# Will this change to a Trainium2 kernel pass its check?

The kernel runs 3 model parts in a row (w2v, aftf, olmo1) on the 8 cores of one Trainium2 chip. It is written with Tile and Bass and kept as a source tree under src/, which a build step joins into one file. The check builds it, runs it in the instruction-level simulator with the race detector on, and compares the outputs with a reference. The source before the change passes.

## The change

~~~diff
--- a/src/schedule.py
+++ b/src/schedule.py
@@ -53,8 +53,10 @@
         gather(K, "hA_d", "hA_s")
         attend.steps(K, both, 4)
         tables.load(K, ACTF.Gelu_apprx_tanh)
-        olmo1_fold.steps(K, olmo1_fold.Fold(K, 0))
-        mlp.run(K, A, range(4), loads=aftf_load.early(K))
+        fold = olmo1_fold.Fold(K, 0)
+        olmo1_fold.steps(K, fold, 9)
+        olmo1_fold.steps(K, fold)
+        mlp.run(K, A, range(4), loads=olmo1_load.gate_up(K, "up11") + aftf_load.early(K))
         mlp.run(K, A, downs=range(4))
         scatter(K, "pA_d0", "pA_s0")
         mlp.run(K, A, downs=range(4, 8))
@@ -76,7 +78,7 @@
         tables.load(K, ACTF.Exp)
         near.flip(K)
         warm.run(K, 20)
-        mix.run(K, aftf_load.late(K) + olmo1_load.gate_up(K, "up11"))
+        mix.run(K, aftf_load.late(K))
         scatter(K, "mix2_d", "mix2_s")
         mlp.run(K, B, (0, 1))
         project.matmuls(K, P, olmo1_load.gate_up(K, "up10", "gate10"))
--- a/src/w2v/enter.py
+++ b/src/w2v/enter.py
@@ -19,7 +19,7 @@
         ready = norms.rstd(s, nc, sc, EPS, a["power"][0:ROWS, 0:1], norms.mean_var(s, nc, sc, rows))
         full = s.pe.n
         for k in range(8):
-            empty(K, s, (s.act, s.dve)[k % 2], a["h0_0"][:, k, :], a.half(k)[:, 0:BLOCK], k, (s.pe, full))
+            empty(K, s, s.dve if k % 3 else s.act, a["h0_0"][:, k, :], a.half(k)[:, 0:BLOCK], k, (s.pe, full))
         for e in (s.act, s.dve):
             s.free((e, e.n), a["h0_0"])
         s.dve.wait(ready)
~~~

## Review

The change moves the up11 load from mix.run to an earlier mlp.run, splits olmo1_fold.steps, and alters the engine choice in enter.py. The order of the stages around the edited places decides which tiles are live there. What does src/schedule.py run before, between and after the edited lines, and with which arguments?

~~~text
$ cat -n src/schedule.py | sed -n '1,80p'
1	from src.aftf import enter, mix, near
2	from src.aftf import groups as aftf_groups
3	from src.aftf import load as aftf_load
4	from src.aftf import plan as aftf_plan
5	from src.common import arena, consts, exchange, finish, mlp, project, stores, tables, warm
6	from src.common.context import Kernel
7	from src.common.types import ACTF
8	from src.olmo1 import down, gateup
9	from src.olmo1 import enter as olmo1_enter
10	from src.olmo1 import fold as olmo1_fold
11	from src.olmo1 import load as olmo1_load
12	from src.olmo1 import plan as olmo1_plan
13	from src.w2v import attend, load, qkv
14	from src.w2v import enter as w2v_enter
15	from src.w2v import config as w2v
16	from src.w2v import plan as w2v_plan
17	from src.w2v.groups import GROUP
18	PLAN = {**consts.PLAN, **w2v_plan.PLAN, **aftf_plan.PLAN, **olmo1_plan.PLAN}
19	def run(tc, ins, outs):
20	    nc = tc.nc
21	    with nc.sbuf_tensor("arena", [128, arena.SIZE // 4], arena.F32) as slab:
22	        K = Kernel(tc, ins, outs, arena.Arena(nc, slab, PLAN))
23	        with tc.manual_schedule():
24	            stages(K)
25	def stages(K):
26	    a, load_ = K.A, K.stream.issue
27	    A, B, (C, D), P = GROUP["A"], GROUP["B"], aftf_groups.STRIPES, aftf_groups.PROJECT
28	    load_(K, "first", load.first(K))
29	    K.read_rank()
30	    load.norm_vectors(K)
31	    consts.make(K)
32	    load_(K, "heads", load.entered(K) + load.heads(K) + aftf_load.positions(K) + load.kept(K))
33	    load.other_vectors(K)
34	    with exchange.round_of(K, 6, "h0_1", "mixA_d", "mixB_d", "hA_d", "pA_d0", "pA_d1"):
35	        load.cast(K, 0, 16)
36	        w2v_enter.run(K)
37	        gather(K, "h0_1", "h0_s")
38	        load.biases(K)
39	        load.cast(K, 16, 39)
40	        near.weigh(K)
41	        qkv.run(K, 0, load.second(K) + olmo1_load.vectors(K) + olmo1_load.gate_up(K, "up00", "up01"))
42	        load.residual(K)
43	        qkv.run(K, 1, olmo1_load.gate_up(K, "gate00"))
44	        load_(K, "olmo1_0", olmo1_load.gate_up(K, "gate01") + aftf_load.vectors(K))
45	        both = attend.Attend(K, (w2v.A, w2v.B))
46	        attend.steps(K, both, 12)
47	        scatter(K, "mixA_d", "mixA_s")
48	        olmo1_load.cast(K)
49	        attend.steps(K, both, 4)
50	        project.matmuls(K, A)
51	        project.norm(K, A)
52	        project.columns(K, A)
53	        gather(K, "hA_d", "hA_s")
54	        attend.steps(K, both, 4)
55	        tables.load(K, ACTF.Gelu_apprx_tanh)
56	        olmo1_fold.steps(K, olmo1_fold.Fold(K, 0))
57	        mlp.run(K, A, range(4), loads=aftf_load.early(K))
58	        mlp.run(K, A, downs=range(4))
59	        scatter(K, "pA_d0", "pA_s0")
60	        mlp.run(K, A, downs=range(4, 8))
61	        pA = scatter(K, "pA_d1", "pA_s1", later=True)
62	        attend.steps(K, both, 5)
63	        pA()
64	        scatter(K, "mixB_d", "mixB_s")
65	        aftf_load.cast(K)
66	    with exchange.round_of(K, 5, "x1_d", "hB_d", "mix2_d", "h2_d0", "h2_d1"):
67	        finish.run(K, A, ("stg2", 0))
68	        enter.run(K, a["yA"])
69	        project.matmuls(K, B)
70	        project.columns(K, aftf_groups.ENTER)
71	        x1 = gather(K, "x1_d", "x1_s", later=True)
72	        project.norm(K, B)
73	        project.columns(K, B)
74	        x1()
75	        gather(K, "hB_d", "hB_s")
76	        tables.load(K, ACTF.Exp)
77	        near.flip(K)
78	        warm.run(K, 20)
79	        mix.run(K, aftf_load.late(K) + olmo1_load.gate_up(K, "up11"))
80	        scatter(K, "mix2_d", "mix2_s")
~~~

The change calls olmo1_fold.steps once with a third argument of 9 and once without one. What does steps do with that count, and which tiles and semaphores does Fold use?

~~~text
$ cat -n src/olmo1/fold.py | sed -n '1,35p'
1	from src.common.section import section
2	from src.common.types import ALU
3	class Fold:
4	    def __init__(self, K, c):
5	        self.K, self.c, self.i, self.scaled, self.added = K, c, 0, [], []
6	        self.todo = [(w, k) for w in ("up", "gate") for k in range(8)]
7	    def into(self, s, _):
8	        self.s = s
9	    def step(self):
10	        if self.i < len(self.todo):
11	            self.scaled.append(self.scale(*self.todo[self.i]))
12	        if 0 < self.i <= len(self.todo):
13	            self.add(*self.todo[self.i - 1])
14	        self.i += 1
15	    def scale(self, w, k):
16	        s, a, nc = self.s, self.K.A, self.K.nc
17	        high, g, t = a[f"{w}{self.c}1"], a["vec3"], a[f"ft{self.c}{self.i % 3}"]
18	        s.last(s.dve, high, g, t)
19	        s.dve.wait(*self.added[-2:-1])
20	        return s.dve.tick(nc.vector.tensor_scalar(out=t[:, :], in0=high[:, k, :], scalar1=g[:, 8 + k : 9 + k], scalar2=None, op0=ALU.mult))
21	    def add(self, w, k):
22	        s, a, nc = self.s, self.K.A, self.K.nc
23	        low, g, t = a[f"{w}{self.c}0"], a["vec3"], a[f"ft{self.c}{(self.i - 1) % 3}"]
24	        s.dve.wait(self.scaled[self.i - 1])
25	        s.last(s.dve, low, g, t)
26	        self.added.append(s.dve.tick(nc.vector.scalar_tensor_tensor(out=low[:, k, :], in0=low[:, k, :], scalar=g[:, k : k + 1], in1=t[:, :], op0=ALU.mult, op1=ALU.add)))
27	def steps(K, fold, n=None):
28	    left = len(fold.todo) + 1 - fold.i
29	    n = left if n is None else min(n, left)
30	    if not n:
31	        return
32	    with section(K, f"fold{fold.c}{fold.i}") as s:
33	        fold.into(s, None)
34	        for _ in range(n):
35	            fold.step()
~~~

The earlier load of up11 needs memory that is free at that time. Where does the olmo1 plan place up11?

~~~text
$ cat -n src/olmo1/plan.py | sed -n '1,27p'
1	from src.common.types import BF16, F32
2	KB = 1024
3	AT = {"gate00": 0, "gate01": 8, "up00": 46, "up01": 54, "gate10": 16, "gate11": 54, "up10": 8, "up11": 54}
4	SPAN = {"gate00": (2, 15), "up00": (2, 15), "gate01": (2, 8), "up01": (2, 8), "gate10": (11, 16), "up10": (9, 16), "gate11": (13, 15), "up11": (9, 12)}
5	DOWN = {"dn00": (70, 13), "dn01": (78, 13), "dn10": (165, 16), "dn11": (26, 16)}
6	PLAN = {
7	    **{n: (o * KB, (128, 8, 512), BF16, *SPAN[n]) for n, o in AT.items()},
8	    **{n: (o * KB, (128, 2, 2048), BF16, since, 17) for n, (o, since) in DOWN.items()},
9	    **{f"ft0{i}": ((16 + i) * KB, (128, 512), BF16, 6, 8) for i in range(3)},
10	    **{f"ft1{i}": ((102 + i) * KB, (128, 512), BF16, 9, 15) for i in range(3)},
11	    "z3_s": (67 * KB, (128, 8, 32), BF16, 15, 16),
12	    "z3_d": (135 * KB, (128, 8, 256), BF16, 11, 16),
13	    **{f"hid3_s{q}": ((62 + q) * KB, (128, 2, 256), BF16, 16, 17) for q in range(4)},
14	    "sg0": (193 * KB, (128, 256), F32, 16, 16),
15	    "sg1": (194 * KB, (128, 256), F32, 16, 16),
16	    "y1T": (66 * KB, (128, 256), BF16, 15, 17),
17	    "p3_s0": (102 * KB, (128, 8, 384), BF16, 17, 17),
18	    "p3_s1": (114 * KB, (128, 8, 128), BF16, 17, 17),
19	    "p3_d0": (127 * KB, (128, 8, 384), BF16, 16, 17),
20	    "p3_d1": (133 * KB, (128, 8, 128), BF16, 16, 17),
21	    "y3T0": (67 * KB, (128, 384), BF16, 17, 17),
22	    "y3T1": (66 * KB + 512, (128, 128), BF16, 17, 17),
23	    "y3_0": (121 * KB, (32, 1536), BF16, 17, 17),
24	    "y3_1": (124 * KB, (32, 512), BF16, 17, 17),
25	    "vec3": (197 * KB + 320, (128, 16), F32, 0, 15),
26	    "vec3_b": (197 * KB + 384, (128, 16), BF16, 0, 5),
27	}
~~~

The placement of tiles in the arena decides whether an early load overlaps a live tile. How does the arena class compute and guard the regions?

~~~text
$ cat -n src/common/arena.py | sed -n '1,28p'
1	from src.common.types import BF16, F32
2	SIZE = 207 * 1024
3	PAIRS = 4
4	def width(shape, dtype):
5	    n = 4 if dtype == F32 else 2
6	    for d in shape[1:]:
7	        n *= d
8	    return n
9	def check(plan):
10	    rows = [(o, o + width(s, t), a, b, n) for n, (o, s, t, a, b) in plan.items()]
11	    for i, (lo, hi, a, b, n) in enumerate(rows):
12	        assert hi <= SIZE and lo % 32 == 0, f"{n} ends at {hi}"
13	        for lo2, hi2, a2, b2, n2 in rows[:i]:
14	            assert hi <= lo2 or hi2 <= lo or b < a2 or b2 < a, f"{n} and {n2} share bytes in stages {max(a, a2)}..{min(b, b2)}"
15	class Arena:
16	    def __init__(self, nc, slab, plan):
17	        check(plan)
18	        base = nc.lookup_mloc(slab).addr
19	        self.t = {n: nc.alloc_sbuf_tensor_at(n, list(s), t, offset=base + o) for n, (o, s, t, _, _) in plan.items()}
20	        for name, shape in (("y0_root", [1280, 1024]), ("y1_root0", [256, 1024]), ("y1_root1", [256, 1024]), ("y2_root0", [256, 1536]), ("y2_root1", [256, 512])):
21	            self.t[name] = nc.dram_tensor(name, shape, BF16)
22	        self.pair = [nc.alloc_psum_tensor(f"pair{i}", [128, 2, 512], F32) for i in range(PAIRS)]
23	    def __getitem__(self, name):
24	        return self.t[name]
25	    def bank(self, i):
26	        return self.pair[i // 2][:, i % 2, :]
27	    def half(self, i):
28	        return self.pair[i // 2][:, i % 2, :].bitcast(BF16)
~~~

The loads go through K.stream, whose file is src/common/stream.py. How does the stream order loads and what does it wait on?

~~~text
$ cat -n src/common/stream.py | sed -n '1,26p'
1	from src.common.section import section, whole
2	RING = 8
3	class Stream:
4	    def __init__(self, tc):
5	        self.ring = [tc.alloc_semaphore(f"load{i}") for i in range(RING)]
6	        self.turn = 0
7	    def put(self, K, s, loads, *marks):
8	        s.sp.wait(*marks)
9	        for tensor, dst, src, *slow in loads:
10	            sem = self.ring[self.turn % RING]
11	            n = s.loads.get(sem.num, 0)
12	            if self.turn >= RING:
13	                K.nc.sync.wait_ge(sem, n)
14	            s.loads[sem.num] = n + 16
15	            K.nc.sync.dma_start(out=dst, in_=src, allow_slow_non_contiguous=bool(slow)).then_inc(sem, 16)
16	            s.done.setdefault((sem, n + 16), []).append(whole(tensor))
17	            self.turn += 1
18	    def issue(self, K, name, loads):
19	        with section(K, "load_" + name) as s:
20	            self.put(K, s, loads)
21	def folded(K, name, src, k=8):
22	    t = K.A[name]
23	    return t, whole(t), K.ins[src][:, :].rearrange("(p k) n -> p k n", k=k)
24	def blocked(K, name, src):
25	    t = K.A[name]
26	    return t, whole(t), K.ins[src][:, :].rearrange("(k p) n -> p k n", p=128)
~~~

The frees that the change leans on are in the section helper s. How do s.free and the engine counters in src/common/section.py work?

~~~text
$ cat -n src/common/section.py | sed -n '1,40p'
1	from contextlib import contextmanager
2	ENGINES = ("tensor", "scalar", "vector", "gpsimd")
3	def whole(t):
4	    return t[tuple(slice(None) for _ in t.shape)]
5	class Clock:
6	    def __init__(self, section, engine, sem):
7	        self.section, self.engine, self.sem, self.n, self.seen = section, engine, sem, 0, {}
8	    def tick(self, step):
9	        step.then_inc(self.sem, 1)
10	        self.n += 1
11	        return self, self.n
12	    def wait(self, *marks):
13	        for clock, n in marks:
14	            if clock.section is self.section and self.seen.get(clock, 0) < n:
15	                self.seen[clock] = n
16	                self.engine.wait_ge(clock.sem, n)
17	class Section:
18	    def __init__(self, nc, sems, done):
19	        self.done, self.at_end, self.loads = done, {}, {}
20	        self.sp = Clock(self, nc.sync, None)
21	        self.clocks = [Clock(self, getattr(nc, e), sem) for e, sem in zip(ENGINES, sems)]
22	        self.pe, self.act, self.dve, self.pool = self.clocks
23	    def free(self, mark, *tensors):
24	        self.done.setdefault((mark[0].sem, mark[1]), []).extend(map(whole, tensors))
25	    def last(self, clock, *tensors):
26	        for t in tensors:
27	            self.at_end[clock, t.name] = t
28	    def close(self):
29	        for (clock, _), t in self.at_end.items():
30	            self.free((clock, clock.n), t)
31	        for c in self.clocks:
32	            if c.n:
33	                self.done.setdefault((c.sem, c.n), [])
34	@contextmanager
35	def section(K, name):
36	    done = {}
37	    with K.nc.named_scope(name), K.tc.tile_critical(name=name, done=done):
38	        s = Section(K.nc, K.sems, done)
39	        yield s
40	        s.close()
~~~

The change in src/w2v/enter.py alters which engine empties which k. How are the two engines and the PSUM halves ordered there?

~~~text
$ cat -n src/w2v/enter.py | sed -n '1,71p'
1	from src.common import norms
2	from src.common.section import section
3	from src.common.types import ACTF, ALU
4	from src.w2v.config import BLOCK, EPS
5	from src.w2v.load import BA, GA
6	TILES, ROWS = 5, 80
7	def run(K):
8	    nc, a, st = K.nc, K.A, K.A["st1"]
9	    with section(K, "enter_w2v") as s:
10	        first = std(K, s, 0, 3, [stats(K, s, t) for t in range(3)][-1])
11	        more = [stats(K, s, t) for t in (3, 4)][-1]
12	        for t in (0, 1, 2):
13	            flip(K, s, t, normalize(K, s, t, first))
14	        second = std(K, s, 3, 5, more)
15	        rows = norms.stats(s, nc, a["xe1"], st[0:ROWS, TILES, :])
16	        for t in (3, 4):
17	            flip(K, s, t, normalize(K, s, t, second))
18	        sc = st[0:ROWS, TILES, :]
19	        ready = norms.rstd(s, nc, sc, EPS, a["power"][0:ROWS, 0:1], norms.mean_var(s, nc, sc, rows))
20	        full = s.pe.n
21	        for k in range(8):
22	            empty(K, s, (s.act, s.dve)[k % 2], a["h0_0"][:, k, :], a.half(k)[:, 0:BLOCK], k, (s.pe, full))
23	        for e in (s.act, s.dve):
24	            s.free((e, e.n), a["h0_0"])
25	        s.dve.wait(ready)
26	        s.pe.wait(s.dve.tick(norms.normalize(nc, a["xe1"][:, :], a["xe1"][:, :], sc)))
27	        row_columns(K, s)
28	        s.last(s.pe, a["ident"], a["xe1"], *(a[f"xt{t}"] for t in range(TILES)))
29	        s.last(s.pool, st, a["power"])
30	        for e in (s.act, s.dve):
31	            s.last(e, a["h0_s"], a["vec1"], st, *a.pair)
32	def stats(K, s, t):
33	    return norms.stats(s, K.nc, K.A[f"xt{t}"], K.A["st1"][:, t, :])
34	def std(K, s, t0, t1, ready):
35	    nc, st = K.nc, K.A["st1"]
36	    for t in range(t0, t1):
37	        ready = norms.mean_var(s, nc, st[:, t, :], ready)
38	    ready = norms.rstd(s, nc, st[:, t0:t1, :], EPS, K.A["power"][:, 0 : t1 - t0], ready)
39	    odd = t0 + 1 - t0 % 2
40	    return norms.shift(s, nc, st[:, odd, :], ready)
41	def normalize(K, s, t, ready):
42	    nc, x, sc = K.nc, K.A[f"xt{t}"][:, :], K.A["st1"][:, t, :]
43	    if t % 2 == 0:
44	        s.dve.wait(ready)
45	        return s.dve.tick(norms.normalize(nc, x, x, sc))
46	    s.act.wait(ready)
47	    return s.act.tick(nc.scalar.activation(out=x, in_=x, func=ACTF.Identity, bias=sc[:, 14:15], scale=sc[:, 1:2]))
48	def flip(K, s, t, ready):
49	    nc, x = K.nc, K.A[f"xt{t}"][:, :].rearrange("p (f k) -> p f k", k=8)
50	    s.pe.wait(ready)
51	    for k in range(8):
52	        step = nc.tensor.transpose(K.A.half(k)[:, 128 * t : 128 * t + 128], x[:, :, k], K.A["ident"][:, :])
53	    return s.pe.tick(step)
54	def empty(K, s, clock, out, in_, k, full):
55	    nc, vec = K.nc, K.A["vec1"]
56	    g, b = vec[:, GA + k : GA + k + 1], vec[:, BA + k : BA + k + 1]
57	    clock.wait(full)
58	    if clock is s.act:
59	        return s.act.tick(nc.scalar.activation(out=out, in_=in_, func=ACTF.Identity, bias=b, scale=g))
60	    return s.dve.tick(nc.vector.tensor_scalar(out=out, in0=in_, scalar1=g, scalar2=b, op0=ALU.mult, op1=ALU.add))
61	def row_columns(K, s):
62	    nc, a = K.nc, K.A
63	    x = a["xe1"][:, :].rearrange("p (f k) -> p f k", k=8)
64	    s.pe.wait((s.act, s.act.n), (s.dve, s.dve.n - 1))
65	    for half, clock in enumerate((s.act, s.dve)):
66	        ps = a.half(6 + half)
67	        for k in range(4):
68	            step = nc.tensor.transpose(ps[:, ROWS * k : ROWS * k + ROWS], x[:, :, 4 * half + k], a["ident"][0:ROWS, 0:ROWS])
69	        full = s.pe.tick(step)
70	        for k in range(4):
71	            empty(K, s, clock, a["h0_s"][:, 4 * half + k, :], ps[:, ROWS * k : ROWS * k + ROWS], 4 * half + k, full)
~~~

up11 sits on the bytes of up01 at 54 KB. Hazards: up11 overwriting up01 before fold 0 reads it; ft02 crossing the new section boundary, where Clock.wait drops older marks; ring counts of the stream; h0_0 and PSUM after the new engine split. Where does mlp.run place its loads?

~~~text
$ cat -n src/common/mlp.py | sed -n '1,58p'
1	from src.common.section import section
2	from src.common.types import ACTF
3	def chunks(T):
4	    n = 8 if 8 * T <= 512 else 4
5	    return [(r, n) for r in range(0, 8, n)]
6	class Banks:
7	    def __init__(self, K, s):
8	        self.K, self.s, self.i, self.emptied = K, s, 0, []
9	    def take(self, n):
10	        self.s.pe.wait(*self.emptied[-2:-1] if self.i > 1 else ())
11	        self.i += 1
12	        return self.K.A.bank(6 + (self.i - 1) % 2)[:, 0:n]
13	    def give(self, mark):
14	        self.emptied.append(mark)
15	        return mark
16	def up(K, s, p, banks, tiles):
17	    nc, a, T = K.nc, K.A, p.T
18	    h, w, hid = a[p.hd], a[p.wup], a[p.hid]
19	    for j in tiles:
20	        for r0, nr in chunks(T):
21	            ps = banks.take(nr * T)
22	            for k in range(8):
23	                cols = h[:, r0 : r0 + nr, T * k : T * k + T]
24	                mm = nc.tensor.matmul(ps, lhsT=w[:, k, 128 * j : 128 * j + 128], rhs=cols, start=k == 0, stop=k == 7)
25	            s.act.wait(s.pe.tick(mm))
26	            b, out = a[p.vec][:, p.bup + j : p.bup + j + 1], hid[:, j, r0 * T : r0 * T + nr * T]
27	            s.last(s.pe, h, w)
28	            s.last(s.act, hid, a[p.vec], a.pair[3])
29	            banks.give(s.act.tick(nc.scalar.activation(out=out, in_=ps, func=ACTF.Gelu_apprx_tanh, bias=b)))
30	            yield
31	def down(K, s, p, banks, tiles):
32	    nc, a, T = K.nc, K.A, p.T
33	    w, hid = a[p.wdn], a[p.hid]
34	    s.pe.wait(*banks.emptied[-1:])
35	    for j in tiles:
36	        for r0, nr in chunks(T):
37	            ps = banks.take(nr * T)
38	            for k in range(4):
39	                mm = nc.tensor.matmul(ps, lhsT=w[:, k, 128 * j : 128 * j + 128], rhs=hid[:, k, r0 * T : r0 * T + nr * T], start=k == 0, stop=k == 3)
40	            e, copy = ((s.dve, nc.vector.tensor_copy), (s.act, nc.scalar.copy))[banks.i % 2]
41	            e.wait(s.pe.tick(mm))
42	            out = a[f"{p.ps}{j // 4}"]
43	            s.last(s.pe, w, hid)
44	            s.last(e, out, a.pair[3])
45	            banks.give(e.tick(copy(out[:, r0 : r0 + nr, T * (j % 4) : T * (j % 4) + T], ps.rearrange("p (s t) -> p s t", t=T))))
46	            yield
47	def run(K, p, ups=(), downs=(), beside=None, loads=(), every=1):
48	    a = K.A
49	    with section(K, f"mlp_{p.hid}_{len(ups)}{len(downs)}") as s:
50	        banks = Banks(K, s)
51	        if beside:
52	            beside.into(s, (4,))
53	        for steps in (up(K, s, p, banks, ups), down(K, s, p, banks, downs)):
54	            for _ in steps:
55	                if banks.i == 1:
56	                    K.stream.put(K, s, loads, (s.pe, 1))
57	                if beside and banks.i % every == 0:
58	                    beside.step()
~~~

Section hands its done map to tile_critical, and the sections share K.sems. What do the pages in docs/ say on done and on what a section waits for at entry?

~~~text
$ grep -rnE 'done=|tile_critical|manual_schedule' docs
(library or docs, not printed)
~~~

The search in docs pointed to programming-models/02-tile.md lines 118 to 184. Which waits does Tile add per engine with done, and are same-engine reads across sections covered?

~~~text
$ cat -n docs/trainium-docs/programming-models/02-tile.md | sed -n '116,190p'
(library or docs, not printed)
~~~

The Tile page, read at lines 116 to 190, says that, under done=, a body's instructions are held behind earlier uses of their tensors, with a listed tile counting as free at its value, and that placements made by alloc_sbuf_tensor_at with differing names and common bytes count as aliases. That answers the ft02 and up01 waits. Does src/olmo1/gateup.py read up01 or up11 besides the fold?

~~~text
$ cat -n src/olmo1/gateup.py | sed -n '1,26p'
1	from src.common.section import section
2	from src.common.types import ACTF, ALU
3	def quarter(K, q, loads=()):
4	    nc, a = K.nc, K.A
5	    z, hid = a["z3_d"], a[f"hid3_s{q}"]
6	    half = q // 2
7	    with section(K, f"gateup{q}") as s:
8	        for j in range(2):
9	            ps, sg = a.pair[j], a[f"sg{j}"]
10	            for i, w in enumerate(("gate", "up")):
11	                for c in range(8):
12	                    piece = a[f"{w}{half}0"]
13	                    lhsT = piece[:, c, :].rearrange("p (m j) -> p m j", j=4)[:, :, 2 * (q % 2) + j]
14	                    s.last(s.pe, piece)
15	                    step = nc.tensor.matmul(ps[:, i, 0:256], lhsT=lhsT, rhs=z[:, :, 32 * c : 32 * c + 32], start=c == 0, stop=c == 7)
16	                full = s.pe.tick(step)
17	                if s.pe.n == 1:
18	                    K.stream.put(K, s, loads, full)
19	                if i == 0:
20	                    s.act.wait(full)
21	                    ready = s.act.tick(nc.scalar.activation(out=sg[:, :], in_=ps[:, 0, 0:256], func=ACTF.Silu))
22	            s.dve.wait(full, ready)
23	            done = s.dve.tick(nc.vector.tensor_tensor(out=hid[:, j, :], in0=sg[:, :], in1=ps[:, 1, 0:256], op=ALU.mult))
24	            s.free(done, a.pair[j], sg)
25	        s.last(s.pe, z)
26	        s.last(s.dve, hid)
~~~

The last lines show that gateup lines 10 to 12 read pieces ending in 0, so neither up01 nor up11. Does the changed kernel run clean, as these lines suggest?

## Verdict

1. The change splits fold 0 after its first nine steps (0 to 8), loads up11 in mlp of A instead of mix, and gives DVE the k of enter not divisible by 3.
2. up11 shares 54 KB with up01 (olmo1/plan.py line 3). Fold todo puts the eight up columns first, so section fold00 holds every up01 read of the fold; fold.py line 18 lists up01 at its last DVE count. By the Tile page, uses of such aliases are ordered at the edges of a section, so the load waits for that count. Gateup lines 10 to 12 read only pieces ending in 0. The plan assertion in arena.py line 14 leaves no third tile there in stages 2 to 12.
3. ft02 is written at step 8 and read at step 9, across the boundary, where Clock.wait drops the old mark. Lines 18 and 25 list it, so Tile adds the wait. Step 11 waits for added[8], a mark of the new section.
4. Ring: mlp takes its semaphores in turn from the ring of eight; stream.py line 13 waits for the section's count, and Tile adds the entry count. SP waits for a fold already ahead on DVE, so no cycle shows.
5. Enter: all empties wait for full; h0_0 is listed at both clocks. Before banks 6 and 7 are rewritten, PE waits for the ACT count (k=6) and the DVE normalize after k=7 (lines 26 and 64).
6. The heaviest risk, up11 over up01, is closed by step 2. Rounding of the DVE path is likely harmless.

Forecast: passes.

## The check

~~~text
tile_stack_w2v_aftf_olmo1.py: 38 modules, 1258 lines
Relative error of output 0 in the simulator: 3.564e-03
Relative error of output 1 in the simulator: 4.761e-03
Relative error of output 2 in the simulator: 5.818e-03
1 passed
~~~

## What the pass rests on

The check passed, which bears out that the lines showed no failing access. Safety rests most on the last DVE count at which fold.py line 18 lists up01 before up11 loads over it. Where does the library name RaceCondition?

~~~text
$ grep -rnE 'RaceCondition|race_detect|RaceDetect|happens.before|vector.clock' lib/concourse
(library or docs, not printed)
~~~

A listed count that is too low leaves the load free to start during the fold, and the outcome turns on how the detector judges it. What do the pages in docs/ say about the simulator's race detector and the orders it accepts?

~~~text
$ grep -rnE '[Rr]ace detector|RaceCondition|detect.*race' docs
(library or docs, not printed)
~~~

RaceCondition is at line 41 of lib/concourse/race_detector.pyi; the pages printed no full rule. Does the load of up11 race with fold 0 once up01 is listed as finished at the first DVE count of fold00 instead of its last?

fold.py line 18 lists up01 as finished at the last DVE count of section fold00. Tile makes the up11 load, an alias at 54 KB, wait for that count. With up01 of fold 0 listed at DVE count 1, the load on SP waits for the first scale alone, while the scales of k=1 to 7 still read up01. The PE tick in mlp.run line 56 likely carries no order from the fold. The run should fail with a data race between the DMA write of up11 and a DVE read of up01.

~~~diff
--- a/src/olmo1/fold.py
+++ b/src/olmo1/fold.py
@@ -15,7 +15,11 @@
     def scale(self, w, k):
         s, a, nc = self.s, self.K.A, self.K.nc
         high, g, t = a[f"{w}{self.c}1"], a["vec3"], a[f"ft{self.c}{self.i % 3}"]
-        s.last(s.dve, high, g, t)
+        s.last(s.dve, g, t)
+        if self.c or w == "gate":
+            s.last(s.dve, high)
+        elif k == 0:
+            s.free((s.dve, 1), high)
         s.dve.wait(*self.added[-2:-1])
         return s.dve.tick(nc.vector.tensor_scalar(out=t[:, :], in0=high[:, k, :], scalar1=g[:, 8 + k : 9 + k], scalar2=None, op0=ALU.mult))
     def add(self, w, k):
~~~

Likely a data race: the run should raise RaceCondition, naming the DMA write of up11 on the SP queue and a DVE tensor_scalar read of up01 in section fold00, since count 1 covers only k=0.

~~~text
tile_stack_w2v_aftf_olmo1.py: 38 modules, 1262 lines
E   concourse.bass_interp.WorkerRaceCondition: Worker process crashed during simulation: 1 (exit code 1), 2 (exit code 1), 3 (exit code 1), 4 (exit code 1), 5 (exit code 1), 6 (exit code 1), 7 (exit code 1), 8 (exit code 1)
E   Worker 1 raised bass_rust.RaceCondition: Single-core race (core 0)
E   WRITE(timed_kernel/up11_208) without proper synchronization with prior op READ(timed_kernel/up01_204) which is DVE instruction #126, but this WRITE is only synchronized with DVE instructions through #125. The current op is SDMA packets on HWDGE queue of SP (qSPDynamicHW) engines 0,1,2,3,4,5,6,7,8,9,10,11,12,13,14,15 (#35 on engine 0).
E   Prior Instruction I-1188 : DVE TensorScalarPtr out=[dt.bfloat16@timed_kernel/ft01_214_set:[[512, 128], [1, 512]]] in=[dt.bfloat16@timed_kernel/up01_204_set+512:[[4096, 128], [1, 512]], dt.float32@timed_kernel/vec3_236_set+9:[[16, 128], [1, 1]]] op0=AluOpType.mult reverse0=False op1=AluOpType.bypass reverse1=False apply_transpose=False is_tensor_scalar_addr=False is_scalar_tensor_tensor=False is_tensor_tensor_scan=False negate_second_output=False  update:S[steps_vector]++1 layer=timed_kernel/fold00
E   Current Instruction I-1266 :  SP DMACopy wait:S[load3]>=64 out=[dt.bfloat16@timed_kernel/up11_208_set:[[4096, 128], [512, 8], [1, 512]]] in=[dt.bfloat16@olmo1_w_up_set+1049088:[[1024, 1024], [1, 1], [1, 512]]] queue=qSPDynamicHW mode=Copy oob_is_err=True cce_op=AluOpType.bypass single_packet=False ant_dge_precooked=False  update:S[load3]+=16 layer=timed_kernel/mlp_hidA_40
E   Prior READ AP: PhysicalAccessPattern(ap=[[4096, 128], [1, 512]], offset=512, dtype=dt.bfloat16, dynamic_ap_info=None, memref='timed_kernel/up01_204', memsetref='timed_kernel/up01_204_set', shape_register=None, bass_ap=None)
E   Current WRITE AP: PhysicalAccessPattern(ap=[[4096, 128], [512, 8], [1, 512]], offset=0, dtype=dt.bfloat16, dynamic_ap_info=None, memref='timed_kernel/up11_208', memsetref='timed_kernel/up11_208_set', shape_register=None, bass_ap=None)
E   Shadow view of prior READ:58
E   Shadow view of current WRITE:325
E   Prior Instruction Traceback:
E     File "test_sim_stack_w2v_aftf_olmo1.py", line 1161, in test_tile_stack_w2v_aftf_olmo1
E       _rtest()
E     File "test_sim_stack_w2v_aftf_olmo1.py", line 867, in test_tile_stack_w2v_aftf_olmo1
E       _ret = tile_stack_w2v_aftf_olmo1_kernel(tc, ins, outs)
E     File "src/main.py:6, in tile_stack_w2v_aftf_olmo1_kernel
E       schedule__run(tc, ins, outs)
E     File "src/schedule.py:24, in schedule__run
E       schedule__stages(K)
E     File "src/schedule.py:57, in schedule__stages
E       olmo1_fold__steps(K, fold, 9)
E     File "src/olmo1/fold.py:39, in olmo1_fold__steps
E       fold.step()
E     File "src/olmo1/fold.py:11, in step
E       self.scaled.append(self.scale(*self.todo[self.i]))
E     File "src/olmo1/fold.py:24, in scale
E       return s.dve.tick(nc.vector.tensor_scalar(out=t[:, :], in0=high[:, k, :], scalar1=g[:, 8 + k : 9 + k], scalar2=None, op0=common_types__ALU.mult))
E   Current Instruction Traceback:
E     File "test_sim_stack_w2v_aftf_olmo1.py", line 1161, in test_tile_stack_w2v_aftf_olmo1
E       _rtest()
E     File "test_sim_stack_w2v_aftf_olmo1.py", line 867, in test_tile_stack_w2v_aftf_olmo1
E       _ret = tile_stack_w2v_aftf_olmo1_kernel(tc, ins, outs)
E     File "src/main.py:6, in tile_stack_w2v_aftf_olmo1_kernel
E       schedule__run(tc, ins, outs)
E     File "src/schedule.py:24, in schedule__run
E       schedule__stages(K)
E     File "src/schedule.py:59, in schedule__stages
E       common_mlp__run(K, A, range(4), loads=olmo1_load__gate_up(K, "up11") + aftf_load__early(K))
E     File "src/common/mlp.py:56, in common_mlp__run
E       K.stream.put(K, s, loads, (s.pe, 1))
E     File "src/common/stream.py:15, in put
E       K.nc.sync.dma_start(out=dst, in_=src, allow_slow_non_contiguous=bool(slow)).then_inc(sem, 16)
E   caused by RuntimeError: in instruction I-1266: OpDebugInfo(OpDebugInfoData { op_name: None, tensorizer_id: None, filename: Some("tile_stack_w2v_aftf_olmo1.py"), lineno: Some(59), bass_funcname: Some("common_stream__Stream.put"), kernel_name: Some("test_tile_stack_w2v_aftf_olmo1:timed_kernel/mlp_hidA_40"), 
E   (The other workers' errors are in this exception's `raised`, and on stderr.)
1 failed
~~~

## Why

In src/olmo1/fold.py, line 18 lists up01, at 54 KB, as finished at the last DVE count of section fold00. The up11 load, issued on SP in mlp.run of A, writes the same bytes. The changed kernel passed. With up01 of fold 0 listed at DVE count 1 instead, worker 1 raised RaceCondition: the DMA write of up11 was synchronized with DVE only through #125, while the prior read of up01 in fold00 was #126. This bears out that the listed count ordered the load behind those reads; the runs do not isolate the ft02 wait across the two fold sections, the ring semaphores or the engine split in src/w2v/enter.py. The load of up11 held where up01 was listed at its section's last DVE count, and raced where count 1 left later reads uncovered.

Read before the verdict: src/schedule.py:1-80, src/olmo1/fold.py:1-35, src/olmo1/plan.py:1-27, src/common/arena.py:1-28, src/common/stream.py:1-26, src/common/section.py:1-40, src/w2v/enter.py:1-71, src/common/mlp.py:1-58, docs/trainium-docs/programming-models/02-tile.md:116-190, src/olmo1/gateup.py:1-26.
